# Will this change to a Trainium2 kernel pass its check?

The kernel runs 3 model parts in a row (gptneo, yuan, nllbd) on the 8 cores of one Trainium2 chip. It is written with Tile and Bass and kept as a source tree under src/, which a build step joins into one file. The check builds it, runs it in the instruction-level simulator with the race detector on, and compares the outputs with a reference. The source before the change passes.

## The change

~~~diff
--- a/src/common/memory.py
+++ b/src/common/memory.py
@@ -2,11 +2,12 @@
 from src.common.types import F32, U8
 class Memory:
     def __init__(self, nc):
-        self.nc, self.placed = nc, {}
+        self.nc, self.placed, self.named = nc, {}, set()
         slab = nc.alloc_sbuf_tensor("arena", [128, TOP], U8)
         self.base = nc.lookup_mls(slab).memorylocations[0].addr
         self.banks = [nc.alloc_psum_tensor(f"bank{i}", [128, 512], F32) for i in range(8)]
     def __getitem__(self, name):
+        self.named.add(name)
         if name not in self.placed:
             if name in SBUF:
                 at, shape, dtype = SBUF[name]
@@ -23,4 +24,8 @@
         dims = "abc"[: len(shape)]
         sizes = dict(zip(dims, shape))
         return flat[:, :n].rearrange(f"p ({' '.join(dims)}) -> p {' '.join(dims)}", **sizes)
+    def touched(self):
+        names = sorted(self.named)
+        banks = {PSUM[n][0] for n in names if n in PSUM}
+        return [self.placed[n] for n in names if n in SBUF] + [self.banks[b][:] for b in sorted(banks)]
 
--- a/src/main.py
+++ b/src/main.py
@@ -22,8 +22,12 @@
             schedule.run(core)
         with tc.tile_critical(name="decode", sync_engine=EngineType.Pool):
             schedule.decode(core)
-        with tc.tile_critical(name="finish", sync_engine=EngineType.Pool):
+        done = {}
+        mem.named.clear()
+        with tc.tile_critical(name="finish", sync_engine=EngineType.Pool, done=done):
             schedule.finish(core)
+            nc.gpsimd.nop().then_inc(core.sem["n_end"], 1)
+            done[core.sem["n_end"], 1] = mem.touched()
         tc.no_sync_barrier()
     nc.sync.dma_start(outs[0][:, :], mem["y0"].rearrange("p r f -> p (r f)"))
     for c in range(2):
--- a/src/nllbd/plan.py
+++ b/src/nllbd/plan.py
@@ -3,7 +3,7 @@
 from src.yuan.plan import NEXT, SOURCES
 SEMS = ["n_gb", "n_rows", "n_rowa", "n_rowv", "n_mem", "n_meme", "n_pay", "n_payt", "n_paye", "n_payc", "n_stat", "n_u", "n_post"]
 SEMS += ["n_flip", "n_flipe", "n_sc", "n_max", "n_exp", "n_prob", "n_pt", "n_pte", "n_ptv", "n_mix", "n_mixe", "n_x", "n_xc", "n_xs"]
-SEMS += ["n_ht", "n_hida", "n_hidv", "n_dn", "n_dna", "n_dnv", "n_y2", "n_y2e", "n_clear", "n_y1_left", "n_y2_left"]
+SEMS += ["n_ht", "n_hida", "n_hidv", "n_dn", "n_dna", "n_dnv", "n_y2", "n_y2e", "n_end", "n_clear", "n_y1_left", "n_y2_left"]
 SLOTS = [f"n_pay_{s}" for s in SITES] + ["n_mix_a", "n_mix_c", "n_parts"]
 REMOTE = ["n_y1_first", "n_y2_first"]
 MEM, W_CK, W_CV = (SOURCES + i for i in range(3))
~~~

## Review

The diff adds a done dictionary to the critical section "finish" in src/main.py, filled from mem.touched(). The first question is what src/main.py runs before, inside and after that section, and which accesses follow tc.no_sync_barrier().

~~~text
$ cat -n src/main.py | sed -n '1,50p'
1	from concourse.mybir import EngineType
2	from src import schedule
3	from src.common import exchange
4	from src.common.core import Core
5	ALL = ("core_a", "core_b", "hbm")
6	def input_shard_spec():
7	    cols, rows, vec = (None, ALL), (ALL, None), (ALL,)
8	    spec = {"gptneo_w_up": cols, "gptneo_b_up": vec, "gptneo_b_down": vec, "gptneo_w_down": rows}
9	    spec |= {f"yuan_w_{n}": cols for n in "qkv"}
10	    spec |= {f"yuan_{n}_past": (None, ALL, None, None) for n in "kv"}
11	    for n in ("q", "k", "v", "o", "cq", "ck", "cv", "co", "up", "down"):
12	        spec[f"nllbd_w_{n}"] = rows if n == "down" else cols
13	        spec[f"nllbd_b_{n}"] = vec
14	    return spec
15	def tile_stack_gptneo_yuan_nllbd_kernel(tc, ins, outs):
16	    nc = tc.nc
17	    core = Core(tc, ins, schedule.SEMS, schedule.REMOTE)
18	    mem = core.mem
19	    with exchange.opened(core, schedule.SLOTS) as cc:
20	        core.open(cc, schedule.SLOTS)
21	        with tc.tile_critical(name="layers"):
22	            schedule.run(core)
23	        with tc.tile_critical(name="decode", sync_engine=EngineType.Pool):
24	            schedule.decode(core)
25	        with tc.tile_critical(name="finish", sync_engine=EngineType.Pool):
26	            schedule.finish(core)
27	        tc.no_sync_barrier()
28	    nc.sync.dma_start(outs[0][:, :], mem["y0"].rearrange("p r f -> p (r f)"))
29	    for c in range(2):
30	        half = outs[1][:, 1024 * c : 1024 * c + 1024].rearrange("p (r f) -> p r f", r=8)
31	        nc.sync.dma_start(half, mem["y1"][:, :, 128 * c : 128 * c + 128])
32	    nc.scalar.dma_start(outs[2][:, :], mem["y2"].rearrange("p r f -> p (r f)"))
~~~

src/main.py lines 28 to 32 read y0 and y1 on nc.sync and y2 on nc.scalar after the barrier at line 27. Line 26 of src/main.py calls schedule.finish; which functions define finish and which lines name n_clear, n_y1_left, n_y2_left or no_sync_barrier?

~~~text
$ grep -rnE 'def finish|\.finish\(|n_clear|_left|no_sync_barrier|tile_critical|n_y2e|y1_first|y2_first' src
src/main.py:21:        with tc.tile_critical(name="layers"):
src/main.py:23:        with tc.tile_critical(name="decode", sync_engine=EngineType.Pool):
src/main.py:25:        with tc.tile_critical(name="finish", sync_engine=EngineType.Pool):
src/main.py:26:            schedule.finish(core)
src/main.py:27:        tc.no_sync_barrier()
src/nllbd/norm.py:22:        pool.wait_ge(sem["n_clear"], 2)
src/nllbd/reduce.py:17:    dve.tensor_copy(mem["n_y2_own"], acc).then_inc(sem["n_y2e"], 1)
src/nllbd/reduce.py:18:    pool.wait_ge(sem["n_y2e"], 1)
src/nllbd/reduce.py:26:        pool.memset(mem[name].bitcast(F32), 0.0).then_inc(sem["n_clear"], 1)
src/nllbd/plan.py:6:SEMS += ["n_ht", "n_hida", "n_hidv", "n_dn", "n_dna", "n_dnv", "n_y2", "n_y2e", "n_clear", "n_y1_left", "n_y2_left"]
src/nllbd/plan.py:8:REMOTE = ["n_y1_first", "n_y2_first"]
src/schedule.py:88:def finish(core):
src/common/exchange.py:24:            pool.remote_dma(out[:, rank], own, sem[name + "_first"], sem[name + "_left"], to.pnc, to.rid, mask)
src/common/exchange.py:30:        pool.wait_ge(sem[name + ("_left" if rank else "_first")], mask.bit_count() if rank else FIRST_ARRIVED)
~~~

The diff passes done= to tile_critical in src/main.py, and those lines did not show what it means. Where in the library are tile_critical, its done parameter and no_sync_barrier defined or used?

~~~text
$ grep -rnE 'tile_critical|no_sync_barrier|\bdone\b' lib/concourse
(library or docs, not printed)
~~~

The src grep showed schedule.finish at src/schedule.py line 88; the library grep pointed to lib/concourse/tile_rust.pyi lines 823 to 854 for no_sync_barrier and done=. What does a critical section with done= make later readers wait for, and what must the dictionary contain?

~~~text
$ cat -n lib/concourse/tile_rust.pyi | sed -n '815,894p'
(library or docs, not printed)
~~~

The src grep pointed to schedule.finish at src/schedule.py line 88. Which calls does finish make, in what order, and which calls of decode stand before it?

~~~text
$ cat -n src/schedule.py | sed -n '45,110p'
45	    softmax.new_value(core, 0)
46	    sources.flip(core)
47	    scores.cached(core, 1, range(16, 32))
48	    sources.keys(core)
49	    values.run(core, 0, range(2))
50	    softmax.run(core, 1)
51	    values.close(core, 0)
52	    softmax.new_value(core, 1)
53	    values.run(core, 1, range(3))
54	    values.close(core, 1)
55	    values.send(core)
56	    prepare.rows(core, 0)
57	    warm.run(core, 5, "warm", core.mem["y_v1"][:, 0, :])
58	    output.run(core, 0)
59	    norms.send(core, 0, core.mem["y1_own"][:, 0:128], core.mem["y1_own"][:, 0:128])
60	def decode(core):
61	    mem = core.mem
62	    w = mem["n_w_qkv"].rearrange("p r n -> p (r n)")[:, 0:512]
63	    stream.issue(core, core.nc.scalar, nllbd.late(core, "a"), nllbd.W_O)
64	    warm.run(core, 8, "n_rowp", w)
65	    norms.project(core, 0)
66	    total.clear(core)
67	    queries.run(core, 0)
68	    attend.run(core, 0)
69	    prepare.rows(core, 1)
70	    output.run(core, 1)
71	    warm.run(core, 4, "n_pt0", w)
72	    residual.add(core, 0)
73	    norms.send(core, 1, mem["n_x"], mem["n_x_bf"])
74	    residual.keep(core, 0)
75	    stream.issue(core, core.nc.scalar, nllbd.late(core, "c"), nllbd.W_CO)
76	    sources.values(core)
77	    warm.run(core, 4, "n_pt0", w)
78	    norms.project(core, 1)
79	    output.send(core)
80	    queries.run(core, 1)
81	    attend.run(core, 1)
82	    prepare.rows(core, 2)
83	    warm.run(core, 2, "warm", w)
84	    residual.add(core, 1)
85	    norms.send(core, 2, mem["n_x"], mem["n_x_bf"])
86	    residual.keep(core, 1)
87	    exchange.settle(core, "n_y1")
88	def finish(core):
89	    w = core.mem["n_w_qkv"].rearrange("p r n -> p (r n)")[:, 0:512]
90	    warm.run(core, 8, "warm", w)
91	    norms.project(core, 2)
92	    ffn.run(core)
93	    warm.run(core, 9, "n_rowp", w)
94	    total.run(core)
~~~

The src grep showed waits of Pool on n_y2e and clears at src/nllbd/reduce.py lines 18 and 26. Which engines write and read y1 and y2 in that file, and which increments does Pool wait for?

~~~text
$ cat -n src/nllbd/reduce.py | sed -n '1,40p'
1	from src.common import products
2	from src.common.exchange import ARRIVED, settle, to_first
3	from src.common.types import F32
4	from src.common.vectors import WIDTHS, first
5	def run(core):
6	    nc, mem, sem = core.nc, core.mem, core.sem
7	    pe, dve, pool = nc.tensor, nc.vector, nc.gpsimd
8	    acc, at = mem["n_y"], first(WIDTHS, "nllbd_b_down")
9	    pe.wait_ge(sem["n_xc"], 4)
10	    products.row(core, acc, mem["brow"][0:1, at : at + 128])
11	    products.add(core, acc, [mem["n_x_bf"]])
12	    pe.wait_ge(sem["n_x"], 2)
13	    products.add(core, acc, [mem["n_x_lo"]])
14	    pe.wait_ge(sem["n_parts"], ARRIVED)
15	    products.add(core, acc, [mem["n_parts"][:, r, :] for r in range(8)], stop=True).then_inc(sem["n_y2"], 1)
16	    dve.wait_ge(sem["n_y2"], 1)
17	    dve.tensor_copy(mem["n_y2_own"], acc).then_inc(sem["n_y2e"], 1)
18	    pool.wait_ge(sem["n_y2e"], 1)
19	    to_first(core, mem["y2"], mem["n_y2_own"], "n_y2")
20	    settle(core, "n_y2")
21	    pool.wait_ge(sem["sent"], 144)
22	def clear(core):
23	    pool, mem, sem = core.nc.gpsimd, core.mem, core.sem
24	    pool.wait_ge(sem["y_out"], 1)
25	    for name in ("y1", "y2"):
26	        pool.memset(mem[name].bitcast(F32), 0.0).then_inc(sem["n_clear"], 1)
~~~

The src grep showed remote_dma at src/common/exchange.py line 24 and a Pool wait on _left or _first at line 30. Which memory do the sends read and write, and which engine is left waiting?

~~~text
$ cat -n src/common/exchange.py | sed -n '1,50p'
1	from concourse.libnrt import CoreAddress
2	from concourse.replica_groups import get_dma_mask_from_physical, logical_to_physical_core_id
3	SLOTS = ["sent"]
4	ARRIVED = 16
5	LANDING = ["g_got", "y0", "y_mix", "n_got", "n_mixes", "n_parts"]
6	FIRST_ARRIVED = 3 * 16 + 4 * 8
7	def opened(core, slots):
8	    return core.tc.collective(replica_groups=[list(range(8))], sems=len(slots), shared_outs=[core.mem[n] for n in LANDING])
9	def gather(core, out, own, arrived, sent):
10	    slot = core.slot
11	    core.cc.remote_dma_broadcast_einops(out, own, remote_sem=slot[arrived], local_sem=slot[sent], repeat="R p f -> S p R f")
12	def scatter(core, out, parts, arrived, sent):
13	    slot = core.slot
14	    core.cc.remote_dma_broadcast_einops(out, parts, remote_sem=slot[arrived], local_sem=slot[sent], rearrange="R p S f -> S p R f")
15	def arms(core):
16	    for arm in core.nc.gpsimd.switch_core_id():
17	        rank = arm.logical % 8
18	        first = logical_to_physical_core_id(arm.logical - rank, arm.node_id_4)
19	        yield rank, get_dma_mask_from_physical(int(arm) % 128, first), CoreAddress.from_physical(first)
20	def to_first(core, out, own, name):
21	    pool, sem = core.nc.gpsimd, core.sem
22	    for rank, mask, to in arms(core):
23	        if rank:
24	            pool.remote_dma(out[:, rank], own, sem[name + "_first"], sem[name + "_left"], to.pnc, to.rid, mask)
25	        else:
26	            pool.tensor_copy(out[:, 0], own)
27	def settle(core, name):
28	    pool, sem = core.nc.gpsimd, core.sem
29	    for rank, mask, _ in arms(core):
30	        pool.wait_ge(sem[name + ("_left" if rank else "_first")], mask.bit_count() if rank else FIRST_ARRIVED)
~~~

Hazards so far: on rank 0, pool.tensor_copy at src/common/exchange.py line 26 has no increment, so y2 may still be in flight when the nop raises n_end; y0 and y1 may be outside the list; done= may refuse. Which pages state what done= and an engine nop guarantee?

~~~text
$ grep -rnE 'done=|\bnop\b|no_gpsimd_drain' docs
(library or docs, not printed)
~~~

The stub gave the signature of done= only, and src/schedule.py lines 88 to 94 end with total.run. What do the library sources say of nop on an engine and of its increment against earlier instructions of the engine?

~~~text
$ grep -rnE 'def nop\b|[Nn]op('"'"'s| retires| waits| runs| completes| does)|a nop|NoOp\b.*(order|wait|drain|pipeline)|done=' lib/concourse
(library or docs, not printed)
~~~

The page docs/trainium-docs/memories/02-psum.md, line 212, says that a trailing nop signals dispatch, not completion. The grep also pointed to docs/trainium-docs/programming-models/02-tile.md lines 118 to 160. When does Tile keep the exit drains in spite of done=?

~~~text
$ cat -n docs/trainium-docs/programming-models/02-tile.md | sed -n '116,170p'
(library or docs, not printed)
~~~

Page 02-tile.md, line 160, names the cases in which Tile warns and keeps the drains: a tensor written by the context, or one placed by alloc_sbuf_tensor_at, is missing from the dictionary, or a sem_clear or a dma_reset stands in the body. Listing memory other than a tile is refused at compile time when its bytes overlap a pool or some tensor that does not count as its alias. From the diff's hunks in src/common/memory.py: how are the placed tensors made over the arena?

~~~text
$ cat -n src/common/memory.py | sed -n '1,26p'
1	from src.common.arena import PSUM, SBUF, TOP
2	from src.common.types import F32, U8
3	class Memory:
4	    def __init__(self, nc):
5	        self.nc, self.placed = nc, {}
6	        slab = nc.alloc_sbuf_tensor("arena", [128, TOP], U8)
7	        self.base = nc.lookup_mls(slab).memorylocations[0].addr
8	        self.banks = [nc.alloc_psum_tensor(f"bank{i}", [128, 512], F32) for i in range(8)]
9	    def __getitem__(self, name):
10	        if name not in self.placed:
11	            if name in SBUF:
12	                at, shape, dtype = SBUF[name]
13	                self.placed[name] = self.nc.alloc_sbuf_tensor_at(name, [128, *shape], dtype, offset=self.base + at)[:]
14	            else:
15	                self.placed[name] = self.in_bank(*PSUM[name])
16	        return self.placed[name]
17	    def in_bank(self, bank, shape, dtype):
18	        flat = self.banks[bank][:]
19	        flat = flat if dtype == F32 else flat.bitcast(dtype)
20	        n = 1
21	        for d in shape:
22	            n *= d
23	        dims = "abc"[: len(shape)]
24	        sizes = dict(zip(dims, shape))
25	        return flat[:, :n].rearrange(f"p ({' '.join(dims)}) -> p {' '.join(dims)}", **sizes)
~~~

src/common/memory.py line 13 places SBUF names with alloc_sbuf_tensor_at, so every such tensor of the finish body must reach named, or the drains stay. Does src/ hold tensor references outside Memory, a sem_clear or dma_reset, or a drain on Pool that would close the y2 hazard?

~~~text
$ grep -rnE 'drain|sem_clear|dma_reset|alloc_|\.placed|\.banks|cache\b|\.nop\(|barrier|self\.[a-z_, .]+ = |core\.[a-z_]+ = |dram|const_ap|bias=|no_sync' src
src/main.py:27:        tc.no_sync_barrier()
src/common/flip.py:18:                i = act.activation(out[:, k, :], bank[:, j, :], ACT.Identity, bias=bias[:, k : k + 1], scale=scale)
src/common/core.py:4:        self.tc, self.nc, self.ins = tc, tc.nc, ins
src/common/core.py:5:        self.mem = Memory(tc.nc)
src/common/core.py:6:        self.sem = {n: tc.alloc_semaphore(n) for n in names}
src/common/core.py:7:        self.sem |= {n: tc.alloc_semaphore(n, fresh=True) for n in remote}
src/common/core.py:9:        self.cc, self.slot = cc, dict(zip(slots, cc.sems))
src/common/memory.py:5:        self.nc, self.placed = nc, {}
src/common/memory.py:6:        slab = nc.alloc_sbuf_tensor("arena", [128, TOP], U8)
src/common/memory.py:7:        self.base = nc.lookup_mls(slab).memorylocations[0].addr
src/common/memory.py:8:        self.banks = [nc.alloc_psum_tensor(f"bank{i}", [128, 512], F32) for i in range(8)]
src/common/memory.py:10:        if name not in self.placed:
src/common/memory.py:13:                self.placed[name] = self.nc.alloc_sbuf_tensor_at(name, [128, *shape], dtype, offset=self.base + at)[:]
src/common/memory.py:15:                self.placed[name] = self.in_bank(*PSUM[name])
src/common/memory.py:16:        return self.placed[name]
src/common/memory.py:18:        flat = self.banks[bank][:]
src/common/softmax.py:3:    return core.nc.scalar.activation(out, scores, ACT.Exp, bias=shift, scale=scale, accum_out=total)
src/build.py:45:        self.name, self.text = name, path_of(name).read_text()
src/build.py:46:        self.tree = ast.parse(self.text, str(path_of(name)))
src/build.py:47:        self.prefix = "" if name == "src.main" else name.removeprefix("src.").replace(".", "_") + "__"
src/build.py:48:        self.names, self.modules, self.drop, self.edits, self.strong, self.futures = {}, {}, [], [], set(), []
src/build.py:67:        self.own = bound(n for n in self.tree.body if n not in self.drop)
src/build.py:68:        self.imports = list(dict.fromkeys([m for m, _, _ in self.names.values()] + list(self.modules.values())))
src/yuan/plan.py:11:def cache(core, which, s, first, last):
src/yuan/plan.py:18:    k0, k1 = ([(*cache(core, "k", s, a, b), after[f"k{s}"]) for a, b in PARTS[0]] for s in range(2))
src/yuan/plan.py:19:    v0, v1 = ([(*cache(core, "v", s, a, b), after[f"v{s}"]) for a, b in PARTS[s]] for s in range(2))
~~~

The grep over src/ printed no drain, sem_clear or dma_reset; outside Memory it printed the inputs, kept as self.ins at src/common/core.py line 4. Hazards: the y2 copy on rank 0 is open and likely fires; sends are waited for; completeness of the list is likely. Does the check report the y2 copy against the scalar output DMA?

## Verdict

1. The change makes later conflicting accesses to the memory recorded in mem.named during the body wait for the value n_end >= 1, raised by a Pool nop, in place of the exit of "finish" (src/main.py, src/common/memory.py).
2. Before, without done=, a conflicting access after the section waited by default until the engines of the body had finished (02-tile.md, lines 121 and 135). Afterwards, the DMA of y2 at src/main.py line 32 waits for n_end. tc.no_sync_barrier() at line 27 adds no waits.
3. Remote ranks: settle waits for _left, at src/common/exchange.py line 30, so their sends have left. On rank 0 the same line waits for _first, which covers the arrivals from the others.
4. Rank 0 writes its own part by pool.tensor_copy at exchange.py line 26, with no then_inc. Neither settle nor the wait on sent at src/nllbd/reduce.py line 21 is fed by that copy. The nop is a sequencer instruction and signals dispatch, not completion (02-psum.md, line 212). Nothing orders the copy with the read of y2.
5. Would the drains stay? Placed tensors come from memory.py line 13 and pass through __getitem__, which records them; src/ shows no drain, sem_clear or dma_reset. The drains likely go. Whether every access of the body is recorded was not read in full, so this stays open, as does a refusal because the arena slab shares the bytes.
6. y0 and y1: the sections "layers" and "decode" keep their exit drains, as they have no done=. The heaviest risk is step 4: a race on y2 on rank 0.

Forecast: data race.

## The check

~~~text
tile_stack_gptneo_yuan_nllbd.py: 40 modules, 1180 lines
E   concourse.bass_interp.WorkerRaceCondition: Worker process crashed during simulation: 1 (exit code 1)
E   Worker 1 raised bass_rust.RaceCondition: Single-core race (core 0)
E   READ(timed_kernel/y2_1667) without proper synchronization with prior op WRITE(timed_kernel/y2_1667) which is Pool instruction #34, but this READ is only synchronized with Pool instructions through #33. The current op is SDMA packets on HWDGE queue of Activation (qActDynamicHW) engines 0,1,2,3,4,5,6,7,8,9,10,11,12,13,14,15 (#27 on engine 0).
E   Prior Instruction I-4149 :  PL TensorCopy out=[dt.bfloat16@timed_kernel/y2_1667_set:[[1024, 128], [1, 128]]] in=[dt.bfloat16@timed_kernel/n_y2_own_4136_set:[[128, 128], [1, 128]]]  layer=timed_kernel
E   Current Instruction I-6198 : ACT DMACopy wait:S[n_end]>=1 out=[dt.bfloat16@out_2_set:[[1024, 128], [1, 1024]]] in=[dt.bfloat16@timed_kernel/y2_1667_set:[[1024, 128], [1, 1024]]] queue=qActDynamicHW mode=Copy oob_is_err=True cce_op=AluOpType.bypass single_packet=False ant_dge_precooked=True  update:S[DMAHW1_88]+=16 layer=timed_kernel
E   Prior WRITE AP: PhysicalAccessPattern(ap=[[1024, 128], [1, 128]], offset=0, dtype=dt.bfloat16, dynamic_ap_info=None, memref='timed_kernel/y2_1667', memsetref='timed_kernel/y2_1667_set', shape_register=None, bass_ap=None)
E   Current READ AP: PhysicalAccessPattern(ap=[[1024, 128], [1, 1024]], offset=0, dtype=dt.bfloat16, dynamic_ap_info=None, memref='timed_kernel/y2_1667', memsetref='timed_kernel/y2_1667_set', shape_register=None, bass_ap=None)
E   Shadow view of prior WRITE:283
E   Shadow view of current READ:1748
E   Prior Instruction Traceback:
E     File "test_sim_stack_gptneo_yuan_nllbd.py", line 1161, in test_tile_stack_gptneo_yuan_nllbd
E       _rtest()
E     File "test_sim_stack_gptneo_yuan_nllbd.py", line 867, in test_tile_stack_gptneo_yuan_nllbd
E       _ret = tile_stack_gptneo_yuan_nllbd_kernel(tc, ins, outs)
E     File "src/main.py:28, in tile_stack_gptneo_yuan_nllbd_kernel
E       schedule__finish(core)
E     File "src/schedule.py:94, in schedule__finish
E       nllbd_reduce__run(core)
E     File "src/nllbd/reduce.py:19, in nllbd_reduce__run
E       common_exchange__to_first(core, mem["y2"], mem["n_y2_own"], "n_y2")
E     File "src/common/exchange.py:26, in common_exchange__to_first
E       pool.tensor_copy(out[:, 0], own)
E   Current Instruction Traceback:
E     File "test_sim_stack_gptneo_yuan_nllbd.py", line 1161, in test_tile_stack_gptneo_yuan_nllbd
E       _rtest()
E     File "test_sim_stack_gptneo_yuan_nllbd.py", line 867, in test_tile_stack_gptneo_yuan_nllbd
E       _ret = tile_stack_gptneo_yuan_nllbd_kernel(tc, ins, outs)
E     File "src/main.py:36, in tile_stack_gptneo_yuan_nllbd_kernel
E       nc.scalar.dma_start(outs[2][:, :], mem["y2"].rearrange("p r f -> p (r f)"))
E   caused by RuntimeError: in instruction I-6198: OpDebugInfo(OpDebugInfoData { op_name: None, tensorizer_id: None, filename: Some("tile_stack_gptneo_yuan_nllbd.py"), lineno: Some(1180), bass_funcname: Some("tile_stack_gptneo_yuan_nllbd_kernel"), kernel_name: Some("test_tile_stack_gptneo_yuan_nllbd:timed_kernel"), 
1 failed
~~~

## Finding the cause

The check confirmed a race on y2: the copy at src/common/exchange.py line 26 against the Activation queue DMA, synchronized through Pool instruction 33 while the write is 34. What do the bass sources and stubs say of a drain on an engine and of its increment?

~~~text
$ grep -rnE 'def drain\b|drain\(\)|\.drain\(' lib/concourse
(library or docs, not printed)
~~~

The message shows that the wait for n_end >= 1, which the change raises from a nop, does not cover the earlier copy. Which pages in docs state whether drain().then_inc waits for the completion of earlier Pool instructions?

~~~text
$ grep -rnE 'drain\(\)' docs
(library or docs, not printed)
~~~

The library grep pointed to lib/concourse/bass_primitives_rust.pyi line 185 for drain; the docs grep pointed to 02-psum.md line 214, whose end was cut. Which arguments does drain take, and does its stub state that it ends after earlier work?

~~~text
$ cat -n lib/concourse/bass_primitives_rust.pyi | sed -n '170,200p'
(library or docs, not printed)
~~~

The grep over docs named 02-psum.md line 214, cut in its middle. What does it advise in place of a trailing nop for a completion signal?

~~~text
$ cat -n docs/trainium-docs/memories/02-psum.md | sed -n '208,218p'
(library or docs, not printed)
~~~

The message puts the unsignalled copy in the body of finish. Which Pool instructions does src/ hold?

~~~text
$ grep -rnE 'pool\.|gpsimd' src
src/main.py:29:            nc.gpsimd.nop().then_inc(core.sem["n_end"], 1)
src/gptneo/reduce.py:5:    sem, pool = core.sem, core.nc.gpsimd
src/gptneo/reduce.py:6:    pool.wait_ge(sem["g_pa"], 2)
src/gptneo/reduce.py:7:    pool.wait_ge(sem["g_pv"], 2)
src/gptneo/reduce.py:11:    pe, dve, pool = nc.tensor, nc.vector, nc.gpsimd
src/gptneo/reduce.py:20:    pool.wait_ge(sem["g_y0"], 1)
src/gptneo/plan.py:15:    pool, mem, sem = core.nc.gpsimd, core.mem, core.sem
src/gptneo/plan.py:16:    pool.wait_ge(sem["g_in"], 16)
src/gptneo/plan.py:17:    pool.tensor_copy(mem["x_own"], mem["g_x"][:, bass.ds(pid * 256, 256)]).then_inc(sem["g_own"], 1)
src/nllbd/norm.py:8:    pe, act, dve, pool = nc.tensor, nc.scalar, nc.vector, nc.gpsimd
src/nllbd/norm.py:19:    pool.wait_ge(sem["n_paye"], i + 1)
src/nllbd/norm.py:20:    pool.wait_ge(sem["n_pay"], i + 1)
src/nllbd/norm.py:22:        pool.wait_ge(sem["n_clear"], 2)
src/nllbd/reduce.py:7:    pe, dve, pool = nc.tensor, nc.vector, nc.gpsimd
src/nllbd/reduce.py:18:    pool.wait_ge(sem["n_y2e"], 1)
src/nllbd/reduce.py:21:    pool.wait_ge(sem["sent"], 144)
src/nllbd/reduce.py:23:    pool, mem, sem = core.nc.gpsimd, core.mem, core.sem
src/nllbd/reduce.py:24:    pool.wait_ge(sem["y_out"], 1)
src/nllbd/reduce.py:26:        pool.memset(mem[name].bitcast(F32), 0.0).then_inc(sem["n_clear"], 1)
src/nllbd/ffn.py:7:    pe, act, dve, pool = nc.tensor, nc.scalar, nc.vector, nc.gpsimd
src/nllbd/ffn.py:30:    pool.wait_ge(sem["n_dna"], 1)
src/nllbd/ffn.py:31:    pool.wait_ge(sem["n_dnv"], 1)
src/nllbd/prepare.py:6:    pool, mem, sem = core.nc.gpsimd, core.mem, core.sem
src/nllbd/prepare.py:7:    pool.wait_ge(sem["y_qkv"], 2)
src/nllbd/prepare.py:12:            pool.tensor_copy(mem[f"n_gb_{s}"][:, :, j, :], vec).then_inc(sem["n_gb"], 1)
src/nllbd/attend.py:7:    pe, act, dve, pool = nc.tensor, nc.scalar, nc.vector, nc.gpsimd
src/nllbd/attend.py:45:    pool.wait_ge(sem["n_mixe"], i + 1)
src/schedule.py:21:    pid = core.nc.gpsimd.partition_id()
src/common/norm.py:3:    dve, pool, s = core.nc.vector, core.nc.gpsimd, core.sem[sem]
src/common/norm.py:6:    pool.wait_ge(s, at + 1)
src/common/norm.py:7:    pool.tensor_tensor(out[:, 1:2], out[:, 0:1], core.mem["half"], ALU.pow).then_inc(s, 1)
src/common/consts.py:4:    pool, mem, sem = core.nc.gpsimd, core.mem, core.sem["const"]
src/common/consts.py:6:    pool.memset(mem["half"], -0.5).then_inc(sem, 1)
src/common/consts.py:7:    pool.memset(mem["ones"], 1.0)
src/common/consts.py:8:    pool.memset(ident, 0.0).then_inc(sem, 1)
src/common/consts.py:9:    pool.wait_ge(sem, 2)
src/common/consts.py:10:    pool.affine_select(out=ident, in_=ident, compare_op=ALU.not_equal, fill=1.0, base=0, pattern=[[-1, 128]], channel_multiplier=1).then_inc(sem, 1)
src/common/consts.py:14:    pool, mem, sem = core.nc.gpsimd, core.mem, core.sem
src/common/consts.py:15:    pool.memset(mem["y_px"], 0.0)
src/common/consts.py:16:    pool.memset(mem["y_qx"], 0.0).then_inc(sem["zeros"], 1)
(57 lines in all)
~~~

Page 02-psum.md, line 214, says that a drain with an increment waits until the engine is idle, and the grep over src/ listed the nop at src/main.py line 29. Does raising n_end from a Pool drain order the y2 copy before the output DMA?

The message names a READ of y2 by the Activation queue DMA from src/main.py line 36 (I-6198, which waits for n_end >= 1) against the WRITE by pool.tensor_copy at src/common/exchange.py line 26 (I-4149, Pool instruction 34) on core 0; the read is ordered only through Pool instruction 33. The copy carries no increment. The waits after it, on n_y2_first in settle and on sent, concern transfers and not the copy. The nop at src/main.py line 29 runs on the sequencer, which waits only for dispatch, so n_end can rise while the copy still writes. That line of the change, with done= at line 27 leaving the read of y2 to wait for n_end >= 1 alone, set the race off.

~~~diff
--- a/src/main.py
+++ b/src/main.py
@@ -26,7 +26,7 @@
         mem.named.clear()
         with tc.tile_critical(name="finish", sync_engine=EngineType.Pool, done=done):
             schedule.finish(core)
-            nc.gpsimd.nop().then_inc(core.sem["n_end"], 1)
+            nc.gpsimd.drain().then_inc(core.sem["n_end"], 1)
             done[core.sem["n_end"], 1] = mem.touched()
         tc.no_sync_barrier()
     nc.sync.dma_start(outs[0][:, :], mem["y0"].rearrange("p r f -> p (r f)"))
~~~

With the drain, n_end rises after the Pool copy has completed, so the DMA of y2 is ordered behind it. The remote sends are already waited for by settle. The check likely passes; another memory of the body that n_end does not cover is the remaining risk.

~~~text
tile_stack_gptneo_yuan_nllbd.py: 40 modules, 1180 lines
Relative error of output 0 in the simulator: 2.730e-03
Relative error of output 1 in the simulator: 3.998e-03
Relative error of output 2 in the simulator: 6.328e-03
1 passed
~~~

## Why

On core 0, pool.tensor_copy at src/common/exchange.py line 26 writes part of y2 without an increment. With done= on the section "finish", the Activation queue's DMA of y2 waited for n_end >= 1, raised by a Pool nop. Outside forced strict ordering, by 02-psum.md, line 212, such a nop waits until earlier instructions are dispatched, not completed. The run ended in a RaceCondition: the READ was synchronized with Pool through #33, the WRITE was #34. Replacing the nop by a Pool drain with the same increment, and nothing else, made the check pass, which isolates the instruction that raises n_end.

In these runs, the DMA of y2 after the unsignalled Pool copy held with the section's exit without done= and with n_end raised by a drain, and failed with n_end raised by a nop.

Read before the verdict: src/main.py:1-50, lib/concourse/tile_rust.pyi:815-894, src/schedule.py:45-110, src/nllbd/reduce.py:1-40, src/common/exchange.py:1-50, docs/trainium-docs/programming-models/02-tile.md:116-170, src/common/memory.py:1-26.
